# Will this change to a Trainium2 kernel pass its check?

The kernel runs 3 model parts in a row (persimmon, moonl, qwen317) on the 8 cores of one Trainium2 chip. It is written with Tile and Bass and kept as a source tree under src/, which a build step joins into one file. The check builds it, runs it in the instruction-level simulator with the race detector on, and compares the outputs with a reference. The source before the change passes.

## The change

~~~diff
--- a/src/common/consts.py
+++ b/src/common/consts.py
@@ -22,10 +22,12 @@
         for name, n in vectors:
             small(ctx, self.raw[:, self.at[name] : self.at[name] + n], ctx.ins[name].rearrange("(p k) -> p k", p=P), queue)
         return lambda: ctx.nc.vector.tensor_copy(self.vec[:, first : first + count], self.raw[:, first : first + count])
+    def log_and_exp(self, ctx):
+        ctx.nc.scalar.preload_act_table_set("natural_log_exp_and_others")
     def first(self, ctx):
         nc = ctx.nc
         self.widen_first = self._load(ctx, FIRST, "gpsimd")
-        nc.scalar.preload_act_table_set("natural_log_exp_and_others")
+        self.log_and_exp(ctx)
         nc.gpsimd.memset(self.ident[:], 1.0)
         nc.gpsimd.affine_select(self.ident[:], self.ident[:], pattern=[[-1, P]], compare_op=ALU.is_equal,
                                 fill=0.0, base=0, channel_multiplier=1)
--- a/src/common/types.py
+++ b/src/common/types.py
@@ -4,6 +4,7 @@
 ACT = mybir.ActivationFunctionType
 ALU = mybir.AluOpType
 AX = mybir.AxisListType
+ENGINES = {mybir.EngineType.PE, mybir.EngineType.Activation, mybir.EngineType.DVE}
 CORES = 8
 GROUP = [list(range(CORES))]
 P = 128
--- a/src/moonl/down.py
+++ b/src/moonl/down.py
@@ -1,7 +1,7 @@
 from src.common.arena import Banks
 from src.common.exchange import Exchange
 from src.common.pipeline import Pipeline
-from src.common.types import ALU, BF, F32, OWN, P
+from src.common.types import ALU, BF, ENGINES, F32, OWN, P
 from src.moonl import config as c
 ORDER = (4, 0, 1, 2, 3)
 def tile(ctx, plan, i, pipe, ring):
@@ -29,19 +29,23 @@
         ctx.nc.vector.tensor_tensor(plan.y[lo:hi, a : a + 512], y[lo:hi, :], plan.x3[lo:hi, a : a + 512], ALU.add)
         if done:
             done(a // 512)
-def run(ctx, plan, done, take):
+def run(ctx, plan, squares, normed, send):
     plan.arrived = {i: ctx.tile("m_arrived", [P, c.WIDTH], BF) for i in ORDER}
     plan.y = ctx.tile("m_y1", [c.MY_TOKENS, c.WIDTH], BF)
     pipe, ring, sums = Pipeline(ctx, "m_down"), Banks(ctx, "m_down", range(6)), Banks(ctx, "m_sum", [6, 7])
-    def send(ex, i, part):
+    def scatter(ex, i, part):
         ex.scatter(plan.arrived[i][:], part[:], "R (S j) f -> S (R j) f", j=OWN)
-    with Exchange(ctx, [plan.arrived[ORDER[0]][:]], "m_first") as ex:
-        send(ex, ORDER[0], tile(ctx, plan, ORDER[0], pipe, ring))
-    parts = [tile(ctx, plan, i, pipe, ring) for i in ORDER[1:3]]
-    collect(ctx, plan, ORDER[:1], sums, done)
-    take()
-    with Exchange(ctx, [plan.arrived[i][:] for i in ORDER[1:]], "m_down") as ex:
-        for n, i in enumerate(ORDER[1:]):
-            send(ex, i, parts[n] if n < 2 else tile(ctx, plan, i, pipe, ring))
-    collect(ctx, plan, ORDER[1:], sums)
+    first, *rest = ORDER
+    with ctx.tc.manual_schedule(engines=ENGINES):
+        with Exchange(ctx, [plan.arrived[first][:]], "m_first") as ex:
+            scatter(ex, first, tile(ctx, plan, first, pipe, ring))
+        parts = [tile(ctx, plan, rest[0], pipe, ring)]
+        collect(ctx, plan, [first], sums, squares)
+        normed()
+        parts.append(tile(ctx, plan, rest[1], pipe, ring))
+        send()
+        with Exchange(ctx, [plan.arrived[i][:] for i in rest], "m_down") as ex:
+            for n, i in enumerate(rest):
+                scatter(ex, i, parts[n] if n < 2 else tile(ctx, plan, i, pipe, ring))
+    collect(ctx, plan, rest, sums)
 
--- a/src/persimmon/down.py
+++ b/src/persimmon/down.py
@@ -1,8 +1,7 @@
-from concourse import mybir
 from src.common.arena import Banks
 from src.common.exchange import Exchange
 from src.common.pipeline import Pipeline
-from src.common.types import ALU, BF, CORES, F32, OWN, P
+from src.common.types import ALU, BF, CORES, ENGINES, F32, OWN, P
 from src.persimmon import config as c
 CHUNKS = c.WIDTH // 512
 HALVES = ((0, 1, 2, 3), (4, 5))
@@ -33,7 +32,7 @@
         if a >= 0:
             collect(ctx, plan, a, sums)
             done(a)
-    with Exchange(ctx, [t[:] for t in plan.arrived], "down") as ex, ctx.tc.manual_schedule(engines={mybir.EngineType.PE}):
+    with Exchange(ctx, [t[:] for t in plan.arrived], "down") as ex, ctx.tc.manual_schedule(engines=ENGINES):
         for a in range(CHUNKS):
             part = ctx.tile("part", [P, c.TILES, 512], BF)
             section(ctx, plan, a, HALVES[0], part, pipe, ring)
--- a/src/qwen317/take.py
+++ b/src/qwen317/take.py
@@ -8,15 +8,17 @@
         plan.sums = ctx.tile("q_sums", [P, 8], F32)
     sq = ctx.tile("q_sq", [P, 512], BF)
     ctx.nc.scalar.activation(sq[OWN, :], y1[OWN, 512 * a : 512 * a + 512], ACT.Square, accum_out=plan.sums[OWN, a : a + 1])
-def send(ctx, plan, y1):
+def normed(ctx, plan, y1):
     nc, s = ctx.nc, plan.sums
     nc.vector.scalar_tensor_tensor(s[OWN, 3:4], s[OWN, 0:1], 2.0, s[OWN, 1:2], ALU.mult, ALU.add)
     nc.vector.tensor_tensor(s[OWN, 4:5], s[OWN, 3:4], s[OWN, 2:3], ALU.add)
     norms.inverse_root(ctx, s[OWN, 5:6], s[OWN, 4:5], c.EPS, 1.0 / c.WIDTH, OWN)
-    n = ctx.tile("q_n", [P, c.WIDTH], BF)
+    n = plan.n = ctx.tile("q_n", [P, c.WIDTH], BF)
     nc.vector.tensor_scalar_mul(n[OWN, : c.BEFORE], y1[OWN, :], s[OWN, 5:6])
     nc.vector.tensor_copy(n[OWN, c.BEFORE :], n[OWN, : c.WIDTH - c.BEFORE])
-    spread, ps = n[OWN, :].rearrange("t (p k) -> t k p", k=c.KT), Banks(ctx, "q_hT", [7]).next([P, c.KT, c.BATCH], BF)
+def send(ctx, plan):
+    nc = ctx.nc
+    spread, ps = plan.n[OWN, :].rearrange("t (p k) -> t k p", k=c.KT), Banks(ctx, "q_hT", [7]).next([P, c.KT, c.BATCH], BF)
     for k in range(c.KT):
         nc.tensor.transpose(ps[:, k, :], spread[:, k, :], ctx.const.ident[OWN, OWN])
     own, plan.hT = ctx.tile("q_hT_own", [P, c.KT * c.BATCH], BF), ctx.tile("q_hT", [P, CORES, c.KT * c.BATCH], BF)
--- a/src/schedule.py
+++ b/src/schedule.py
@@ -73,7 +73,7 @@
     m_oproj.run(ctx, plan)
     ctx.stage()
     ring = Banks(ctx, "kT", [2, 3])
-    for quarter in range(4):
+    for quarter in (0, 1):
         q_loads.turn_keys(ctx, after, quarter, keys[quarter], ring)
     q_loads.gain(ctx, after, plan.hg_arrived)
     ctx.stream.hold(plan.hg_arrived)
@@ -81,7 +81,11 @@
     m_up.run(ctx, plan)
     exchange.publish(ctx, 0, plan.y0[:], p.TILES, plan.hg_arrived)
     ctx.stage()
-    m_down.run(ctx, plan, lambda a: take.squares(ctx, after, plan.y, a), lambda: take.send(ctx, after, plan.y))
+    ctx.const.log_and_exp(ctx)
+    m_down.run(ctx, plan, lambda a: take.squares(ctx, after, plan.y, a), lambda: take.normed(ctx, after, plan.y),
+               lambda: take.send(ctx, after))
+    for quarter in (2, 3):
+        q_loads.turn_keys(ctx, after, quarter, keys[quarter], ring)
 def qwen(ctx, before, plan):
     out.begin(ctx, plan, before.y)
     take.copies(ctx, plan)
~~~

## Review

The diff widens manual_schedule to three engines, splits send into normed and send, and moves turn_keys quarters 2 and 3 behind m_down.run in src/schedule.py. From src/schedule.py around that hunk: in what order do stages, stream holds and key quarters stand, and what surrounds m_down.run?

~~~text
$ cat -n src/schedule.py | sed -n '30,105p'
30	    attention.run(ctx, plan, oproj.begin(ctx, plan))
31	    loads.up(ctx, plan)
32	    loads.down(ctx, plan)
33	    ctx.stage()
34	    ctx.const.blocks(ctx)
35	    oproj.run(ctx, plan)
36	    ln2.run(ctx, plan)
37	    ctx.stream.hold(plan.hg_arrived)
38	    m_loads.q(ctx, after)
39	    up.run(ctx, plan)
40	    m_loads.lift(ctx, after)
41	    ctx.stage()
42	    m_loads.tables(ctx, after)
43	    q_loads.masks(ctx, later := Qwen())
44	    q_loads.tables(ctx, later)
45	    finish = down.run(ctx, plan, lambda a: moonl_begins(ctx, plan, after, a), lambda a: load_ahead(ctx, plan, after, a))
46	    ctx.stage()
47	    return finish, later
48	def load_ahead(ctx, before, plan, a):
49	    if a:
50	        ctx.stream.hold(before.sent[a])
51	        m_loads.o(ctx, plan, a - 1)
52	    if a == 1:
53	        m_loads.turn_lift(ctx, plan)
54	def moonl_begins(ctx, before, plan, a):
55	    plan.y0 = before.y
56	    if a < latent.CHUNKS:
57	        latent.squares(ctx, plan, a)
58	    if a == latent.CHUNKS - 1:
59	        latent.norm(ctx, plan)
60	def moonl(ctx, plan, after, finish_before):
61	    latent.turn_own(ctx, plan)
62	    latent.project(ctx, plan)
63	    query.run(ctx, plan)
64	    finish_before()
65	    ctx.stream.hold(plan.lat_arrived)
66	    keys = [q_loads.keys(ctx, quarter) for quarter in range(4)]
67	    m_loads.mlp(ctx, plan)
68	    q_loads.weights(ctx, after)
69	    latent.turn_all(ctx, plan)
70	    m_attention.run(ctx, plan)
71	    m_attention.lift(ctx, plan)
72	    ctx.stage()
73	    m_oproj.run(ctx, plan)
74	    ctx.stage()
75	    ring = Banks(ctx, "kT", [2, 3])
76	    for quarter in range(4):
77	        q_loads.turn_keys(ctx, after, quarter, keys[quarter], ring)
78	    q_loads.gain(ctx, after, plan.hg_arrived)
79	    ctx.stream.hold(plan.hg_arrived)
80	    q_loads.values(ctx, after)
81	    m_up.run(ctx, plan)
82	    exchange.publish(ctx, 0, plan.y0[:], p.TILES, plan.hg_arrived)
83	    ctx.stage()
84	    m_down.run(ctx, plan, lambda a: take.squares(ctx, after, plan.y, a), lambda: take.send(ctx, after, plan.y))
85	def qwen(ctx, before, plan):
86	    out.begin(ctx, plan, before.y)
87	    take.copies(ctx, plan)
88	    ps = q_heads.project(ctx, plan)
89	    q_heads.norm_and_turn(ctx, plan, ps)
90	    exchange.publish(ctx, 1, before.y[:], m.TILES, plan.arrived)
91	    q_attention.run(ctx, plan)
92	    out.run(ctx, plan)
93	def run(ctx):
94	    first, second = Persimmon(), Moonl()
95	    finish, third = persimmon(ctx, first, second)
96	    moonl(ctx, second, third, finish)
97	    qwen(ctx, second, third)
~~~

Lines 75-84 show all four key quarters turned before m_up.run, with no ctx.stage between them and it, and line 66 creates keys before m_loads.mlp; what surrounds m_down.run is one ctx.stage at line 83. From q_loads.turn_keys and q_loads.keys: which tiles do they read and write, where are these names placed, and where is stage defined?

~~~text
$ grep -rnE 'def (turn_keys|keys|stage|tile|hold|small|preload)|q_key|q_kT|k_raw|turn_keys|plan\.kT|places|q_n"|q_hT|q_sq|m_arrived|m_y1|m_down|m_sum' src
src/main.py:8:def tile_stack_persimmon_moonl_qwen317_kernel(tc, ins, outs):
src/qwen317/attention.py:14:        nc.tensor.matmul(s[32 * g : 32 * g + 32, :], qm[:, b, :], plan.kT[b // 8][:, b % 8, :], start=b < c.GROUPS,
src/qwen317/loads.py:18:def keys(ctx, quarter):
src/qwen317/loads.py:22:def turn_keys(ctx, plan, quarter, k_past, ring):
src/qwen317/loads.py:24:        plan.kT = [ctx.tile("q_kT", [P, 8, c.PAST], BF) for _ in range(2)]
src/qwen317/loads.py:31:        evac.copy(ctx, plan.kT[quarter // 2][:, at : at + 2, :], ps[:])
src/qwen317/take.py:9:    sq = ctx.tile("q_sq", [P, 512], BF)
src/qwen317/take.py:16:    n = ctx.tile("q_n", [P, c.WIDTH], BF)
src/qwen317/take.py:19:    spread, ps = n[OWN, :].rearrange("t (p k) -> t k p", k=c.KT), Banks(ctx, "q_hT", [7]).next([P, c.KT, c.BATCH], BF)
src/qwen317/take.py:22:    own, plan.hT = ctx.tile("q_hT_own", [P, c.KT * c.BATCH], BF), ctx.tile("q_hT", [P, CORES, c.KT * c.BATCH], BF)
src/qwen317/heads.py:13:    qk, u, t, sq = (ctx.tile(name, [c.ROWS, 2, c.HEAD], F32) for name in ("q_qk", "q_u", "q_t", "q_sq2"))
src/moonl/down.py:7:def tile(ctx, plan, i, pipe, ring):
src/moonl/down.py:33:    plan.arrived = {i: ctx.tile("m_arrived", [P, c.WIDTH], BF) for i in ORDER}
src/moonl/down.py:34:    plan.y = ctx.tile("m_y1", [c.MY_TOKENS, c.WIDTH], BF)
src/moonl/down.py:35:    pipe, ring, sums = Pipeline(ctx, "m_down"), Banks(ctx, "m_down", range(6)), Banks(ctx, "m_sum", [6, 7])
src/moonl/down.py:43:    with Exchange(ctx, [plan.arrived[i][:] for i in ORDER[1:]], "m_down") as ex:
src/schedule.py:5:from src.moonl import down as m_down
src/schedule.py:77:        q_loads.turn_keys(ctx, after, quarter, keys[quarter], ring)
src/schedule.py:84:    m_down.run(ctx, plan, lambda a: take.squares(ctx, after, plan.y, a), lambda: take.send(ctx, after, plan.y))
src/common/ctx.py:10:    def tile(self, name, shape, dtype):
src/common/ctx.py:12:    def stage(self):
src/common/arena.py:2:from src.common.places import PLACES, SBUF_KB
src/common/arena.py:14:    def tile(self, name, shape, dtype):
src/common/stream.py:9:    def hold(self, wait):
src/common/stream.py:24:def small(ctx, out, in_, queue="scalar"):
src/common/places.py:43:    "m_part": (3, A + 55, A + 58), "m_arrived": (3, A, A + 3, A + 6, A + 16, A + 19), "m_y1": (3, W + 116),
src/common/places.py:47:    "q_kT": (8, W + 16, A + 24), "q_w_qkv": (16, W + 60), "q_w_o": (8, W + 76),
src/common/places.py:48:    "q_sums": (1 / 32, A + 61), "q_sq": (1, A + 22.5), "q_n": (4, W + 119), "q_hT_own": (0.5, W + 123), "q_hT": (4, W + 24),
src/common/places.py:50:    "q_qk": (1, W + 45.125), "q_u": (1, W + 46.125), "q_t": (1, W + 47.125), "q_sq2": (1, W + 48.125), "q_qkv": (0.75, W + 49.125),
src/persimmon/attention.py:13:        nc.tensor.matmul(s[:, a:b], plan.qT[:, h, 128 * i : 128 * i + 128], plan.kT[:, h // 2, a:b], start=True, stop=b < n)
src/persimmon/attention.py:27:    plan.qT, plan.kT = ctx.tile("qT", [P, c.MY_HEADS, c.TOKENS], BF), ctx.tile("kT", [P, c.PAIRS, c.TOKENS], BF)
src/persimmon/qkv.py:36:    evac.copy(ctx, plan.kT[:, :, cols], ps[:, 2:4, :], on="act")
~~~

The schedule lines printed before show that the key quarters reach q_loads. From the hunk in src/moonl/down.py: which banks, engines and waits does the original m_down code use in tile and collect?

~~~text
$ cat -n src/moonl/down.py | sed -n '1,50p'
1	from src.common.arena import Banks
2	from src.common.exchange import Exchange
3	from src.common.pipeline import Pipeline
4	from src.common.types import ALU, BF, F32, OWN, P
5	from src.moonl import config as c
6	ORDER = (4, 0, 1, 2, 3)
7	def tile(ctx, plan, i, pipe, ring):
8	    nc, part, banks = ctx.nc, ctx.tile("m_part", [P, c.WIDTH], BF), [ring.next([P, 512], F32) for _ in range(c.WIDTH // 512)]
9	    with pipe.section() as s:
10	        for a, y in enumerate(banks):
11	            cols = slice(512 * a, 512 * a + 512)
12	            for k in range(c.HT):
13	                last = nc.tensor.matmul(y[:], plan.hid[:, k, i].rearrange("p r j -> p (r j)"), plan.w_down[:, k, cols],
14	                                        start=k == 0, stop=k == c.HT - 1)
15	            engine = ("act", "dve")[(a + i) % 2]
16	            s.wait(engine, "full", s.add("full", last))
17	            s.add(engine, nc.scalar.mul(part[:, cols], y[:], 0.5) if engine == "act" else nc.vector.tensor_scalar_mul(part[:, cols], y[:], 0.5))
18	        s.finish([plan.hid, plan.w_down], "full")
19	        s.finish([part, *banks], "act", "dve")
20	    return part
21	def collect(ctx, plan, tiles, ring, done=None):
22	    n = c.MY_TOKENS
23	    lo, hi = OWN * min(tiles), OWN * (max(tiles) + 1)
24	    for a in range(0, c.WIDTH, 512):
25	        y = ring.next([n, 512], F32)
26	        for t, i in enumerate(tiles):
27	            ctx.nc.tensor.matmul(y[:], ctx.const.pick_i[:, i, :n], plan.arrived[i][:, a : a + 512], start=t == 0,
28	                                 stop=t == len(tiles) - 1)
29	        ctx.nc.vector.tensor_tensor(plan.y[lo:hi, a : a + 512], y[lo:hi, :], plan.x3[lo:hi, a : a + 512], ALU.add)
30	        if done:
31	            done(a // 512)
32	def run(ctx, plan, done, take):
33	    plan.arrived = {i: ctx.tile("m_arrived", [P, c.WIDTH], BF) for i in ORDER}
34	    plan.y = ctx.tile("m_y1", [c.MY_TOKENS, c.WIDTH], BF)
35	    pipe, ring, sums = Pipeline(ctx, "m_down"), Banks(ctx, "m_down", range(6)), Banks(ctx, "m_sum", [6, 7])
36	    def send(ex, i, part):
37	        ex.scatter(plan.arrived[i][:], part[:], "R (S j) f -> S (R j) f", j=OWN)
38	    with Exchange(ctx, [plan.arrived[ORDER[0]][:]], "m_first") as ex:
39	        send(ex, ORDER[0], tile(ctx, plan, ORDER[0], pipe, ring))
40	    parts = [tile(ctx, plan, i, pipe, ring) for i in ORDER[1:3]]
41	    collect(ctx, plan, ORDER[:1], sums, done)
42	    take()
43	    with Exchange(ctx, [plan.arrived[i][:] for i in ORDER[1:]], "m_down") as ex:
44	        for n, i in enumerate(ORDER[1:]):
45	            send(ex, i, parts[n] if n < 2 else tile(ctx, plan, i, pipe, ring))
46	    collect(ctx, plan, ORDER[1:], sums)
~~~

Grep showed src/common/places.py:43-50 placing m_part, m_arrived, q_kT and q_hT and arena.py:14 defining tile; down.py:7-20 showed tile waiting through pipe.section and allocating an m_part tile per call. From places.py, from the top: who else lies on the bytes of q_kT, m_part, m_arrived and the key tiles, and is order between them stated?

~~~text
$ cat -n src/common/places.py | sed -n '1,60p'
1	SBUF_KB = 207.5
2	W, A = 16.5, 145.0
3	def _const(byte, size):
4	    return (size / 1024, byte / 1024)
5	CONST = {
6	    "ident": _const(0, 256), "mask": _const(256, 256), "ones": _const(512, 256), "pick": _const(768, 32),
7	    "vec": _const(800, 480), "eps": (32 / 1024, 1280 / 1024, 1312 / 1024), "own16": _const(1344, 32), "own": _const(1376, 192),
8	    "source": _const(9248, 64), "vec_rows": _const(1632, 256), "vec_raw": _const(1888, 256), "pick_i": _const(2848, 1152),
9	    "stats": (160 / 1024, *((2144 + 160 * i) / 1024 for i in range(4))),
10	    "rows": _const(4000, 4096),
11	    "x_own": _const(8096, 4096),
12	    "q_raw": _const(8096, 1024), "own_row": _const(9120, 64), "head": _const(9184, 32), "head_block": _const(9216, 32),
13	    "table": _const(12192, 3072), "swing": _const(15264, 1536),
14	    "m_turn_k": _const(12192, 512), "m_turn_q": _const(12704, 512), "m_cs": _const(13216, 256),
15	    "q_table": _const(13472, 2048), "of_batch": _const(15520, 1024),
16	}
17	PERSIMMON = {
18	    "w_qkv_in": (24, W + 24), "w_qkv": (24, W),
19	    "w_o": (16, *(W + 24 + 16 * a for a in range(4))),
20	    "w_up": (16, *(W + 88.5 + 16 * m for m in range(2))),
21	    "w_down": (8, W, W + 8, W + 16, W + 120.5),
22	    "h": (24, A), "b_qkv": (1.5, A + 59.5), "bias": (1.5, W + 124.5), "moments": (1 / 32, A + 56.5), "first_moments": (1 / 32, A + 56.625), "all_moments": (1 / 16, A + 56.75), "b_col": (1, A + 57),
23	    "x": (4, *(W + 88.5 + 4 * i for i in range(6))), "n1": (4, *(W + 112.5 + 4 * i for i in range(3))),
24	    "qT": (6, A + 24), "kT": (3, A + 30), "v": (3, A + 33), "sq": (2, A + 36), "qn": (2, A + 38, A + 40), "turned": (1, A + 42, A + 43),
25	    "tmp": (2, A + 44), "p": (1.5, A + 47, A + 48.5, A + 50), "pT": (1.5, A + 51.5, A + 53, A + 54.5),
26	    "one": (1 / 32, *(A + 56 + i / 32 for i in range(16))), "mix_out": (3, A + 56.5), "mix_in": (3, A + 59.5),
27	    "cs": (0.5, A + 46), "gains": (0.5, A + 46.5),
28	    "x1": (8, A + 24), "n2": (4, A + 32), "h2": (3, A + 36), "h2_all": (9, A, A + 3, A + 9, A + 15),
29	    "hid": (12, A + 39), "relu": (1.5, A + 51, A + 52.5, A + 54), "y0": (4, A + 51),
30	    "part": (6, A + 56, A + 32), "arrived": (6, *(A + 6 * a for a in range(4))),
31	}
32	MOONL = {
33	    "m_w_q": (54, W + 24), "m_w_kv": (10.5, W + 78),
34	    "m_w_lift": (18, W + 88.5), "m_w_kT": (9, W + 106.5),
35	    "m_w_o": (12, W, W + 12, A + 39),
36	    "m_w_gu": (24, W + 24), "m_w_down": (12, W + 48),
37	    "m_n1": (3, W + 115.5), "m_h": (2, W + 118.5), "m_lat_own": (1, W + 120.5), "m_lat": (5, A), "m_latT": (5, A + 5),
38	    "m_qT": (2, A + 10), "m_rot": (1.5, A + 12), "m_t1": (3, A + 13.5), "m_t2": (3, W + 121.5), "m_rotT": (1, W + 124.5),
39	    "m_qL": (5.75, A + 32), "m_p": (1.25, A + 56, A + 57.25, A + 58.5), "m_pT": (2, A + 18, A + 20), "m_mixL": (5.75, A + 24),
40	    "m_mixT": (2, A + 30), "m_one": (1 / 32, *(A + 55 + i / 32 for i in range(16))), "m_sq": (1, A + 38),
41	    "m_x3": (6, A + 32), "m_n3": (3, A + 39), "m_h3": (2, A + 42), "m_h3_all": (7.5, W + 88.5, W + 91, W + 96),
42	    "m_hid": (5, A + 44), "m_th": (1.25, A + 10, A + 11.25), "m_gate": (1.25, A + 12.5, A + 13.75),
43	    "m_part": (3, A + 55, A + 58), "m_arrived": (3, A, A + 3, A + 6, A + 16, A + 19), "m_y1": (3, W + 116),
44	}
45	QWEN = {
46	    "k_past": (4, W + 106.5, W + 110.5, W + 84, A + 10), "v_past": (16, W),
47	    "q_kT": (8, W + 16, A + 24), "q_w_qkv": (16, W + 60), "q_w_o": (8, W + 76),
48	    "q_sums": (1 / 32, A + 61), "q_sq": (1, A + 22.5), "q_n": (4, W + 119), "q_hT_own": (0.5, W + 123), "q_hT": (4, W + 24),
49	    "q_h": (4, W + 31), "q_part": (1, W + 35), "q_arrived": (8, W + 36), "q_y2": (1, W + 44), "q_one": (0.125, W + 45),
50	    "q_qk": (1, W + 45.125), "q_u": (1, W + 46.125), "q_t": (1, W + 47.125), "q_sq2": (1, W + 48.125), "q_qkv": (0.75, W + 49.125),
51	    "q_qm": (1, W + 50), "q_p": (1, W + 51), "q_pT": (1, W + 52), "q_dot": (0.5, W + 53), "q_fresh": (0.0625, W + 53.5),
52	    "q_mix": (0.125, W + 53.625),
53	}
54	PLACES = CONST | PERSIMMON | MOONL | QWEN
~~~

The places rows of grep gave the addresses; the sharing rules stay open. From arena.py:14, which the grep printed: how does tile choose a slot, what happens when a live tile lies on the same bytes, and how do Banks share PSUM?

~~~text
$ cat -n src/common/arena.py | sed -n '1,60p'
1	from contextlib import ExitStack
2	from src.common.places import PLACES, SBUF_KB
3	KB = 1024
4	BANK = 2 * KB
5	SIZE = {"bfloat16": 2, "float32": 4}
6	class Arena:
7	    def __init__(self, tc):
8	        self.stack, self.count, self.turns = ExitStack(), 0, {}
9	        self.sb = self.stack.enter_context(tc.sbuf_pool(name="arena", bufs=1))
10	        self.ps = self.stack.enter_context(tc.psum_pool(name="banks", bufs=1))
11	    def _tag(self, name):
12	        self.count += 1
13	        return f"{name}_{self.count}"
14	    def tile(self, name, shape, dtype):
15	        size, *slots = PLACES[name]
16	        turn = self.turns[name] = self.turns.get(name, -1) + 1
17	        offset, need = int(slots[turn % len(slots)] * KB), SIZE[dtype.name]
18	        for n in shape[1:]:
19	            need *= n
20	        assert need <= size * KB and offset + need <= SBUF_KB * KB and offset % 32 == 0, (name, need, size, offset)
21	        return self.sb.tile(shape, dtype, name=name, tag=self._tag(name), offset=offset)
22	    def bank(self, name, shape, dtype, bank):
23	        return self.ps.tile(shape, dtype, name=name, tag=self._tag(name), offset=bank * BANK)
24	    def close(self):
25	        self.stack.close()
26	class Banks:
27	    def __init__(self, ctx, name, banks):
28	        self.mem, self.name, self.banks, self.turn = ctx.mem, name, list(banks), 0
29	    def next(self, shape, dtype):
30	        bank = self.banks[self.turn % len(self.banks)]
31	        self.turn += 1
32	        return self.mem.bank(self.name, shape, dtype, bank)
~~~

The first grep named src/qwen317/loads.py:18-31 for keys and turn_keys; the callers are schedule.py:66 and 77. From that file: which tiles do they use?

~~~text
$ cat -n src/qwen317/loads.py | sed -n '1,70p'
1	import concourse.bass as bass
2	from src.common import evac, order
3	from src.common.arena import Banks
4	from src.common.stream import small
5	from src.common.types import ALU, BF, F32, OWN, P
6	from src.qwen317 import config as c
7	def weights(ctx, plan):
8	    plan.w_qkv = ctx.tile("q_w_qkv", [P, c.KT, 512], BF)
9	    plan.w_o = ctx.tile("q_w_o", [P, c.HEADS_A_KEY, c.WIDTH], BF)
10	    ctx.stream.load(plan.w_qkv, *((plan.w_qkv[:, :, lo:hi], ctx.ins[f"qwen317_w_{name}"].rearrange("(p k) c -> p k c", p=P))
11	                                  for name, lo, hi in (("q", 0, 256), ("k", 256, 384), ("v", 384, 512))))
12	    ctx.stream.rows(plan.w_o, ctx.ins["qwen317_w_o"], order="(k p) c -> p k c")
13	def cache(ctx, name):
14	    return ctx.ins[f"qwen317_{name}_past"].rearrange("b h (p s) e -> p b (h s) e", s=c.ST)
15	def values(ctx, plan):
16	    plan.v_past = ctx.tile("v_past", [P, c.BATCH, c.ST, c.HEAD], BF)
17	    ctx.stream.load(plan.v_past, *((plan.v_past[:, b : b + 8], cache(ctx, "v")[:, b : b + 8]) for b in (0, 8)))
18	def keys(ctx, quarter):
19	    k_past = ctx.tile("k_past", [P, 4, c.ST, c.HEAD], BF)
20	    ctx.stream.load(k_past, (k_past[:], cache(ctx, "k")[:, 4 * quarter : 4 * quarter + 4]))
21	    return k_past
22	def turn_keys(ctx, plan, quarter, k_past, ring):
23	    if quarter == 0:
24	        plan.kT = [ctx.tile("q_kT", [P, 8, c.PAST], BF) for _ in range(2)]
25	    for b in range(0, 4, 2):
26	        ps = ring.next([P, 2, c.PAST], BF)
27	        for a in range(2):
28	            for s in range(c.ST):
29	                ctx.nc.tensor.transpose(ps[:, a, 128 * s : 128 * s + 128], k_past[:, b + a, s, :], ctx.const.ident[:])
30	        at = 4 * (quarter % 2) + b
31	        evac.copy(ctx, plan.kT[quarter // 2][:, at : at + 2, :], ps[:])
32	def masks(ctx, plan):
33	    g = ctx.nc.gpsimd
34	    plan.of_batch, plan.source = ctx.tile("of_batch", [P, c.BATCH, c.PAIR], BF), ctx.tile("source", [P, c.PAIR], BF)
35	    plan.own_row, plan.head = ctx.tile("own_row", [P, c.PAIR], BF), ctx.tile("head", [P, 2], F32)
36	    def where(tile, pattern, base, row, op=ALU.is_equal, fill=0.0):
37	        g.affine_select(tile, tile, pattern=pattern, compare_op=op, fill=fill, base=base, channel_multiplier=row)
38	    g.memset(plan.of_batch[:], 1.0)
39	    for d in range(c.HEADS_A_KEY):
40	        where(plan.of_batch[:, :, 16 * d : 16 * d + 16], [[1, 16], [-1, 16]], 0, 0)
41	    g.memset(plan.source[:], 0.0)
42	    pid, rows = ctx.nc.sync.partition_id(), slice(OWN * c.SOURCE, OWN * c.SOURCE + OWN)
43	    small(ctx, plan.source[64:80, :OWN], ctx.const.ident[rows, bass.ds(pid * OWN, OWN)], "sync")
44	    g.memset(plan.own_row[:], 0.0)
45	    by_four = plan.own_row[:].rearrange("p (d e f) -> p d e f", d=2, f=4)
46	    for n in range(c.GROUPS):
47	        where(by_four[:, :, :, n], [[-16, 2], [-4, 4]], -33 * n, 1, ALU.not_equal, 1.0)
48	    g.memset(plan.head[:], 0.0)
49	    for n in range(c.ROWS // 16):
50	        block = ctx.tile("head_block", [P, 1], F32)
51	        g.memset(block[:], 1.0)
52	        where(block[:], [[0, 1]], -16 * n, 1, ALU.is_ge)
53	        where(block[:], [[0, 1]], 16 * n + 15, -1, ALU.is_ge)
54	        g.tensor_tensor(plan.head[:, n % 2 : n % 2 + 1], plan.head[:, n % 2 : n % 2 + 1], block[:], ALU.add)
55	def tables(ctx, plan):
56	    nc = ctx.nc
57	    plan.table = ctx.tile("q_table", [c.ROWS, 2, 2, c.HEAD], F32)
58	    raw = ctx.tile("q_raw", [c.ROWS, 4, c.HEAD], BF)
59	    for n, name in enumerate(("cos", "sin")):
60	        for half in range(2):
61	            small(ctx, raw[:, n, 64 * half : 64 * half + 64], ctx.ins[f"qwen317_{name}"].broadcast_to([c.ROWS, 64]), "gpsimd")
62	    for n, name in enumerate(("g_qn", "g_kn")):
63	        small(ctx, raw[:, 2 + n, :], ctx.ins[f"qwen317_{name}"].unsqueeze(0).broadcast_to([c.ROWS, c.HEAD]), "gpsimd")
64	    for n, factor in enumerate((c.SCALE, 1.0)):
65	        nc.vector.scalar_tensor_tensor(plan.table[:, n, 0, :], raw[:, 0, :], factor, raw[:, 2 + n, :], ALU.mult, ALU.mult)
66	        for half in range(2):
67	            lo, other = 64 * half, 64 - 64 * half
68	            nc.vector.scalar_tensor_tensor(plan.table[:, n, 1, lo : lo + 64], raw[:, 1, lo : lo + 64], factor * (2 * half - 1),
69	                                           raw[:, 2 + n, other : other + 64], ALU.mult, ALU.mult)
70	def gain(ctx, plan, behind):
~~~

The reads showed k_past slot four at A+10 to A+14, and m_th (A+10, A+11.25) and m_gate (A+12.5, A+13.75) on the same bytes; Arena.tile places by offset without a check of live tiles. q_w_o ends at W+84 and m_h3_all starts at W+88.5, beside k_past slot three. Where in src/ are m_th, m_gate and k_past allocated, and which manual schedules exist?

~~~text
$ grep -rnE '"m_(th|gate|t1|rot|qT|h3_all|w_gu|w_down|x3)"|k_past|manual_schedule|release|\.stage\(|def (stage|hold)|OWN =' src
src/qwen317/config.py:14:    "qwen317_k_past": (None, EIGHT, None, None), "qwen317_v_past": (None, EIGHT, None, None), "qwen317_w_o": (EIGHT, None),
src/qwen317/loads.py:19:    k_past = ctx.tile("k_past", [P, 4, c.ST, c.HEAD], BF)
src/qwen317/loads.py:20:    ctx.stream.load(k_past, (k_past[:], cache(ctx, "k")[:, 4 * quarter : 4 * quarter + 4]))
src/qwen317/loads.py:21:    return k_past
src/qwen317/loads.py:22:def turn_keys(ctx, plan, quarter, k_past, ring):
src/qwen317/loads.py:29:                ctx.nc.tensor.transpose(ps[:, a, 128 * s : 128 * s + 128], k_past[:, b + a, s, :], ctx.const.ident[:])
src/qwen317/take.py:5:OWN = slice(64, 80)
src/moonl/latent.py:32:    plan.t1, plan.t2 = ctx.tile("m_t1", [n, c.HEADS, c.ROT], F32), ctx.tile("m_t2", [n, c.HEADS, c.ROT], F32)
src/moonl/query.py:7:    plan.qT, ring = ctx.tile("m_qT", [P, c.HEADS, n], BF), Banks(ctx, "m_q", [4, 5])
src/moonl/query.py:16:    rot, ring = ctx.tile("m_rot", [n, c.HEADS, c.ROT], BF), Banks(ctx, "m_rot", [1, 2])
src/moonl/up.py:11:    ths, gates = ([ctx.tile(name, [P, 4, n], F32) for _ in range(SLOTS)] for name in ("m_th", "m_gate"))
src/moonl/attention.py:43:    with ctx.tc.manual_schedule(engines={mybir.EngineType.PE}):
src/moonl/loads.py:20:    plan.w_gu = ctx.tile("m_w_gu", [P, 2, c.KT, c.MY_HIDDEN], BF)
src/moonl/loads.py:21:    plan.w_down = ctx.tile("m_w_down", [P, c.HT, c.WIDTH], BF)
src/moonl/oproj.py:10:    ring = Banks(ctx, "m_x3", [4, 5, 6])
src/moonl/oproj.py:30:    rows, plan.x3 = ctx.tile("m_n3", [n, c.WIDTH], BF), ctx.tile("m_x3", [n, c.WIDTH], F32)
src/moonl/oproj.py:37:    plan.hg, plan.hg_arrived = gather_chunks(ctx, "m_norm", "m_h3_all", own, n, CHUNKS)
src/schedule.py:33:    ctx.stage()
src/schedule.py:41:    ctx.stage()
src/schedule.py:46:    ctx.stage()
src/schedule.py:72:    ctx.stage()
src/schedule.py:74:    ctx.stage()
src/schedule.py:83:    ctx.stage()
src/common/ctx.py:12:    def stage(self):
src/common/stream.py:9:    def hold(self, wait):
src/common/places.py:36:    "m_w_gu": (24, W + 24), "m_w_down": (12, W + 48),
src/common/places.py:38:    "m_qT": (2, A + 10), "m_rot": (1.5, A + 12), "m_t1": (3, A + 13.5), "m_t2": (3, W + 121.5), "m_rotT": (1, W + 124.5),
src/common/places.py:41:    "m_x3": (6, A + 32), "m_n3": (3, A + 39), "m_h3": (2, A + 42), "m_h3_all": (7.5, W + 88.5, W + 91, W + 96),
src/common/places.py:42:    "m_hid": (5, A + 44), "m_th": (1.25, A + 10, A + 11.25), "m_gate": (1.25, A + 12.5, A + 13.75),
src/common/places.py:46:    "k_past": (4, W + 106.5, W + 110.5, W + 84, A + 10), "v_past": (16, W),
src/common/types.py:10:OWN = P // CORES
src/persimmon/down.py:36:    with Exchange(ctx, [t[:] for t in plan.arrived], "down") as ex, ctx.tc.manual_schedule(engines={mybir.EngineType.PE}):
src/persimmon/attention.py:50:    with ctx.tc.manual_schedule(engines={mybir.EngineType.PE}):
~~~

The placement rows show the shared bytes, but not what Tile does when a tile is placed on bytes of a tile that is read afterwards. Arena.tile calls the pool's tile with an offset. Which files in lib/concourse hold the rule for overlap, release and a blocked tile?

~~~text
$ grep -rnE 'overlap|[Dd]eadlock|released|use.after|slot.*wait' lib/concourse
(library or docs, not printed)
~~~

Grep over src/ printed m_th and m_gate at src/moonl/up.py:11, allocated SLOTS at a time, and k_past read at loads.py:29 alone; deadlock code stands in lib/concourse/tile_scheduler.py:129-146. From up.py:11: are these tiles written during m_up.run, before the moved turn_keys for quarter 3, and by which engines?

~~~text
$ cat -n src/moonl/up.py | sed -n '1,45p'
1	from src.common.arena import Banks
2	from src.common.pipeline import Pipeline
3	from src.common.types import ACT, ALU, BF, CORES, F32, OWN, P
4	from src.moonl import config as c
5	RING, SLOTS = 6, 2
6	def run(ctx, plan):
7	    nc, n = ctx.nc, c.MY_TOKENS
8	    plan.hid = ctx.tile("m_hid", [P, c.HT, c.TILES, CORES, OWN], BF)
9	    ring = Banks(ctx, "m_gu", range(2, 2 + RING))
10	    banks = [ring.next([P, 4, n], F32) for _ in range(RING)]
11	    ths, gates = ([ctx.tile(name, [P, 4, n], F32) for _ in range(SLOTS)] for name in ("m_th", "m_gate"))
12	    with Pipeline(ctx, "m_up", ("full", "act", "mid", "dve")).section() as s:
13	        begun = 0
14	        for m in range(c.HT):
15	            ys = {}
16	            for half in range(2):
17	                for part in range(2):
18	                    s.wait("tensor", "dve", (begun - RING) // 2 + 1)
19	                    ys[half, part] = banks[begun % RING]
20	                    begun += 1
21	            step = 1 if m == 0 else len(plan.hg)
22	            for first in range(0, len(plan.hg), step):
23	                for (half, part), y in ys.items():
24	                    for lo, hi, h in plan.hg[first : first + step]:
25	                        h4 = h[:].rearrange("p r (k t) -> p r k t", t=n)
26	                        for k in range(lo, hi):
27	                            last = nc.tensor.matmul(y[:], plan.w_gu[:, part, k, 128 * m : 128 * m + 128],
28	                                                    h4[:, 4 * half : 4 * half + 4, k - lo, :], start=k == 0, stop=k == c.KT - 1)
29	                    if hi == c.KT:
30	                        full = s.add("full", last)
31	                        _finish(ctx, plan, s, m, half, part, y, full, ths, gates)
32	        s.finish([plan.w_gu, *(h for _, _, h in plan.hg)], "full")
33	        s.finish([plan.hid, *banks, *ths, *gates], "dve")
34	def _finish(ctx, plan, s, m, half, part, y, full, ths, gates):
35	    nc, pair = ctx.nc, s.count["dve"]
36	    th, gate = ths[pair % SLOTS], gates[pair % SLOTS]
37	    if part == 0:
38	        s.wait("act", "full", full)
39	        s.wait("act", "dve", pair - SLOTS + 1)
40	        s.wait("dve", "act", s.add("act", nc.scalar.activation(th[:], y[:], ACT.Tanh, scale=0.5)))
41	        s.add("mid", nc.vector.scalar_tensor_tensor(gate[:], th[:], 1.0, y[:], ALU.add, ALU.mult))
42	        return
43	    out = plan.hid[:, m, :, 4 * half : 4 * half + 4, :].rearrange("p i r j -> p r i j")
44	    g4, u4 = (t.rearrange("p r (i j) -> p r i j", j=OWN) for t in (gate[:], y[:]))
45	    s.wait("dve", "full", full)
~~~

The lib grep pointed to tile_scheduler_rust.pyi:25 on a slot wait or byte wait and its releaser, and to tile_scheduler.py:129-146 raising on a parked frame. What do the pages in docs/ say of tiles placed on the same offset, when the older one is released, and what a read after that gives?

~~~text
$ grep -rnE 'overlap|[Rr]eleas|deadlock|offset=|stale' docs
(library or docs, not printed)
~~~

Lines 11-43 of up.py show th written by nc.scalar.activation and gate by nc.vector.scalar_tensor_tensor in m_up.run, ahead of the moved turn_keys. SKILL.md:167 pointed to pool.tile with an offset. What does lib/concourse/tile.py say of an offset, of waiting for the older tile and of its later use?

~~~text
$ grep -rnE 'offset=|`offset`|same bytes|on its bytes|later (read|use|access)|last (use|access|reader)|still (read|use)|byte wait|bytes.*(wait|free|live|tile)|releas.*tile' lib/concourse/tile.py
(library or docs, not printed)
~~~

The tile.py lines 740-2735 do not show the rule for a placed tile; 2735 pointed to the Rust pool trace, whose stubs are .pyi files. What does the scheduler stub say of offset, a tile that is released by an overlapping one, and a later access?

~~~text
$ grep -rnE 'tile_rust.*offset|[Oo]ffset.*(overlap|tile|share|release)|(overlap|share).*(tile|bytes).*(wait|release|deadlock|live|access)|(after|once).*(its|tile).*(release|overwritten)|releaser|evict|auto.?release|implicit.*release|DeadlockInfo:' lib/concourse/tile_scheduler_rust.pyi
(library or docs, not printed)
~~~

The stub lines 24-27 show that Tile knows a byte wait with a waiter and a releaser; they do not show when a placed tile is released. The overlap of k_past quarter 3 with m_th and m_gate weighs most. The check is to show: does the build find a cycle of waits?

## Verdict

1. The change moves turn_keys for quarters 2 and 3 from before m_up.run (schedule.py:76-81) to after m_down.run. Their k_past tiles, allocated at line 66, stay live until then.
2. arena.py:16-17 takes slots in turn; places.py:46 gives quarter 2 W+84 to W+88 and quarter 3 A+10 to A+14. Quarter 2 lies between q_w_o (to W+84) and m_h3_all (from W+88.5).
3. places.py:42 puts m_th at A+10 and A+11.25 and m_gate at A+12.5 and A+13.75. up.py:11 allocates both slots of each; up.py:40-41 writes them by nc.scalar.activation and nc.vector.scalar_tensor_tensor. They overlap quarter 3.
4. Before, the transposes of loads.py:29 came earlier in program order, so m_th could wait for them. Now m_th likely waits for the release of k_past, behind the moved transposes. These need kT banks 2 and 3, which m_gu (banks 2-7, up.py:9) and m_down (banks 0-5) hold first, and they follow m_down, which needs m_hid. That closes a cycle: deadlock.
5. The release rule was not read; a stub names byte waits with a releaser. If placement ended k_past instead, it would be a bad read. Weighed as less likely.
6. Open: the three-engine manual order, bank 7 shared by m_sum and q_hT, q_n beside m_y1 as before the change (W+116 to W+119, closed by places.py:43 and 48), and the table preload.

Forecast: deadlock.

## The check

~~~text
tile_stack_persimmon_moonl_qwen317.py: 43 modules, 1531 lines
E   concourse.bass_interp.DeadlockException: Deadlock detected!
E   Tile m_gate_3356 (needed by I-4956, InstRemoteWaitInc from src/common/pipeline.py:15) is waiting for a slot of tag 'm_gate_492' of pool 'arena' (bufs=1); live tiles on the bytes of that tag's free slots: k_past_2813.
E   Tile m_th_3355 (needed by I-4955, InstRemoteWaitInc from src/common/pipeline.py:15) is waiting for a slot of tag 'm_th_491' of pool 'arena' (bufs=1); live tiles on the bytes of that tag's free slots: k_past_2813.
E   Tile m_th_3354 (needed by I-4954, InstRemoteWaitInc from src/common/pipeline.py:15) is waiting for a slot of tag 'm_th_490' of pool 'arena' (bufs=1); live tiles on the bytes of that tag's free slots: k_past_2813.
E   Tile m_gate_3357 (needed by I-4957, InstRemoteWaitInc from src/common/pipeline.py:15) is waiting for a slot of tag 'm_gate_493' of pool 'arena' (bufs=1); live tiles on the bytes of that tag's free slots: k_past_2813.
E   If tiles on the same bytes must be live at the same time, give one of them other bytes, for example with offset= or a larger ring window.
Core 0 deadlocked waiting for tile slot m_gate_3356 (space=SB, bytes=163840, tag=Some("m_gate_492_arena_95")) in I-4956
Core 0 deadlocked waiting for tile slot m_th_3355 (space=SB, bytes=163840, tag=Some("m_th_491_arena_95")) in I-4955
Core 0 deadlocked waiting for tile slot m_th_3354 (space=SB, bytes=163840, tag=Some("m_th_490_arena_95")) in I-4954
Core 0 deadlocked waiting for tile slot m_gate_3357 (space=SB, bytes=163840, tag=Some("m_gate_493_arena_95")) in I-4957
(cores stuck: [0]; every core's waits and its program are in check.log)
1 failed
~~~

## Finding the cause

The check reported slot waits of m_th and m_gate on the bytes of live tile k_past_2813. The bytes W+103.5 to W+106.5 and W+126 to W+128.5 look free during m_up by places.py. Who writes or allocates m_w_lift, m_rotT, w_down and bias?

~~~text
$ grep -rnE '"(m_w_lift|m_w_kT|m_rotT|w_down|bias|m_h3_all|x|n1|w_up|m_t2|m_n1)"|w_lift|def (gather_chunks|lift)|rotT' src
src/moonl/latent.py:16:    rows = ctx.tile("m_n1", [n, c.WIDTH], BF)
src/moonl/latent.py:32:    plan.t1, plan.t2 = ctx.tile("m_t1", [n, c.HEADS, c.ROT], F32), ctx.tile("m_t2", [n, c.HEADS, c.ROT], F32)
src/moonl/query.py:25:    plan.rotT = ctx.tile("m_rotT", [P, c.TILES, c.PAIRS, 16], BF)
src/moonl/query.py:26:    ps = Banks(ctx, "m_rotT", [3]).next([P, c.PAIRS, n], BF)
src/moonl/query.py:29:    evac.copy(ctx, plan.rotT[:].rearrange("p i a j -> p a i j"), ps[:].rearrange("p a (i j) -> p a i j", j=16))
src/moonl/query.py:30:def lift(ctx, plan):
src/moonl/attention.py:16:        nc.tensor.matmul(s[:, a:b], plan.rotT[lo : lo + 64, i].rearrange("p a j -> p (a j)"), plan.latT[lo : lo + 64, c.LT, a:b],
src/moonl/attention.py:63:def lift(ctx, plan):
src/moonl/attention.py:70:                nc.tensor.matmul(ps[:, h - lo, :], plan.w_lift[:, k, h, 128:], plan.mixL[:, k, h % 2, h // 2, :],
src/moonl/loads.py:12:def lift(ctx, plan):
src/moonl/loads.py:13:    plan.w_lift = ctx.tile("m_w_lift", [P, c.LT, c.HEADS, 256], BF)
src/moonl/loads.py:14:    ctx.stream.rows(plan.w_lift, ctx.ins["moonl_w_lift"], order="(k p) c -> p k c", view=plan.w_lift.rearrange("p k h e -> p k (h e)"))
src/moonl/loads.py:41:    plan.w_kT, ring = ctx.tile("m_w_kT", [P, c.HEADS, c.LAT], BF), Banks(ctx, "m_kT", [7, 6])
src/moonl/loads.py:46:                ctx.nc.tensor.transpose(ps[:, a, 128 * k : 128 * k + 128], plan.w_lift[:, k, h + a, 0:128], ctx.const.ident[:])
src/moonl/oproj.py:37:    plan.hg, plan.hg_arrived = gather_chunks(ctx, "m_norm", "m_h3_all", own, n, CHUNKS)
src/common/places.py:20:    "w_up": (16, *(W + 88.5 + 16 * m for m in range(2))),
src/common/places.py:21:    "w_down": (8, W, W + 8, W + 16, W + 120.5),
src/common/places.py:22:    "h": (24, A), "b_qkv": (1.5, A + 59.5), "bias": (1.5, W + 124.5), "moments": (1 / 32, A + 56.5), "first_moments": (1 / 32, A + 56.625), "all_moments": (1 / 16, A + 56.75), "b_col": (1, A + 57),
src/common/places.py:23:    "x": (4, *(W + 88.5 + 4 * i for i in range(6))), "n1": (4, *(W + 112.5 + 4 * i for i in range(3))),
src/common/places.py:34:    "m_w_lift": (18, W + 88.5), "m_w_kT": (9, W + 106.5),
src/common/places.py:37:    "m_n1": (3, W + 115.5), "m_h": (2, W + 118.5), "m_lat_own": (1, W + 120.5), "m_lat": (5, A), "m_latT": (5, A + 5),
src/common/places.py:38:    "m_qT": (2, A + 10), "m_rot": (1.5, A + 12), "m_t1": (3, A + 13.5), "m_t2": (3, W + 121.5), "m_rotT": (1, W + 124.5),
src/common/places.py:41:    "m_x3": (6, A + 32), "m_n3": (3, A + 39), "m_h3": (2, A + 42), "m_h3_all": (7.5, W + 88.5, W + 91, W + 96),
src/common/exchange.py:29:def gather_chunks(ctx, stream, place, own, n, counts):
src/persimmon/attention.py:58:        qkv.bias_rows(ctx, plan, Banks(ctx, "bias", [6, 7]))
src/persimmon/loads.py:7:        plan.xs[i] = ctx.tile("x", [P, c.WIDTH], BF)
src/persimmon/loads.py:35:    plan.w_up = columns(ctx, "persimmon_w_up", "w_up", [P, c.KT, 512], 2, "(p k) c -> p k c")
src/persimmon/loads.py:37:    plan.w_down = columns(ctx, "persimmon_w_down", "w_down", [P, c.HT, 512], 4, "(k p) c -> p k c")
src/persimmon/qkv.py:14:    plan.bias = ctx.tile("bias", [P, 3, c.MY_COLS], BF)
src/persimmon/ln1.py:19:    n = ctx.tile("n1", [P, c.WIDTH], BF)
~~~

The read of schedule.py printed ctx.stage() calls, and the first grep placed stage at src/common/ctx.py:12. What does a stage close or open?

~~~text
$ cat -n src/common/ctx.py | sed -n '1,30p'
1	from src.common.arena import Arena
2	from src.common.consts import Consts
3	from src.common.stream import Stream
4	class Ctx:
5	    def __init__(self, tc, ins, outs):
6	        self.tc, self.nc = tc, tc.nc
7	        self.ins, self.outs = {k: v[:] for k, v in ins.items()}, [v[:] for v in outs]
8	        self.mem, self.stream, self.flip = Arena(tc), Stream(self), 0
9	        self.const = Consts(self)
10	    def tile(self, name, shape, dtype):
11	        return self.mem.tile(name, shape, dtype)
12	    def stage(self):
13	        self.tc.no_sync_barrier()
14	    def turn(self):
15	        self.flip ^= 1
16	        return self.flip
~~~

The grep showed m_rotT ending at W+125.5, w_lift read last in src/moonl/attention.py:70 and m_h3_all ending by W+103.5 at most; ctx.py:13 shows that a stage is tc.no_sync_barrier. To find out: does the kernel pass with m_th and m_gate off the bytes of k_past?

The message names m_th and m_gate (src/moonl/up.py:11) waiting for bytes that the live k_past tile holds. In src/common/places.py the fourth k_past slot is A+10 to A+14; m_th lies at A+10 and A+11.25, m_gate at A+12.5 and A+13.75, so all four overlap it. The moved loop in src/schedule.py turns quarter 3 after m_down.run, so the tile stays live through m_up.run. The transposes of quarter 3 come after m_down, which needs m_hid, which m_up writes by way of m_th and m_gate: a cycle. The patch gives m_th W+103.5 to W+106, above m_h3_all (at most to W+103.5) and below k_past at W+106.5, and m_gate W+126 to W+128.5, above q_hT_own (to W+123.5) and m_rotT (to W+125.5) and ending where A begins.

~~~diff
--- a/src/common/places.py
+++ b/src/common/places.py
@@ -39,7 +39,7 @@
     "m_qL": (5.75, A + 32), "m_p": (1.25, A + 56, A + 57.25, A + 58.5), "m_pT": (2, A + 18, A + 20), "m_mixL": (5.75, A + 24),
     "m_mixT": (2, A + 30), "m_one": (1 / 32, *(A + 55 + i / 32 for i in range(16))), "m_sq": (1, A + 38),
     "m_x3": (6, A + 32), "m_n3": (3, A + 39), "m_h3": (2, A + 42), "m_h3_all": (7.5, W + 88.5, W + 91, W + 96),
-    "m_hid": (5, A + 44), "m_th": (1.25, A + 10, A + 11.25), "m_gate": (1.25, A + 12.5, A + 13.75),
+    "m_hid": (5, A + 44), "m_th": (1.25, W + 103.5, W + 104.75), "m_gate": (1.25, W + 126, W + 127.25),
     "m_part": (3, A + 55, A + 58), "m_arrived": (3, A, A + 3, A + 6, A + 16, A + 19), "m_y1": (3, W + 116),
 }
 QWEN = {
~~~

The build likely finds no cycle, since k_past quarter 3 shares no bytes with tiles of m_up or m_down, and the check likely passes with the turns of quarters 2 and 3 still after m_down. The three-engine manual schedule remains the least examined part.

~~~text
tile_stack_persimmon_moonl_qwen317.py: 43 modules, 1531 lines
Relative error of output 0 in the simulator: 3.826e-03
Relative error of output 1 in the simulator: 5.262e-03
Relative error of output 2 in the simulator: 5.652e-03
1 passed
~~~

## Why

The fourth k_past slot in src/common/places.py is A+10 to A+14, and m_th and m_gate, allocated at src/moonl/up.py:11, had slots between A+10 and A+15. The change to src/schedule.py moved the turning of quarter 3, which reads that k_past tile, from before m_up.run to after m_down.run. The build then stopped with a deadlock: two m_th and two m_gate tiles waited for slots on bytes of the live k_past_2813. Moving only m_th and m_gate to other bytes, with the turns left after m_down.run, gave a pass. The runs do not isolate which dependency kept the transposes from going first; the message names no kT bank. The kernel passed where quarter 3's k_past was turned before m_up.run or shared no bytes with m_th and m_gate, and failed where neither was so.

Read before the verdict: src/schedule.py:30-105, src/moonl/down.py:1-50, src/common/places.py:1-60, src/common/arena.py:1-60, src/qwen317/loads.py:1-70, src/moonl/up.py:1-45.
